# Will this change to a Trainium2 kernel pass its check?

The kernel runs 3 model parts in a row (switch, bloom560, glmedge) on the 8 cores of one Trainium2 chip. It is written with Tile and Bass and kept as a source tree under src/, which a build step joins into one file. The check builds it, runs it in the instruction-level simulator with the race detector on, and compares the outputs with a reference. The source before the change passes.

## The change

~~~diff
--- a/src/bloom560/outproj.py
+++ b/src/bloom560/outproj.py
@@ -15,7 +15,7 @@
 def project(k):
     nc, a = k.nc, k.a
     ticks = []
-    for lo, hi in HALVES:
+    for lo, hi in ((0, 512), (512, 768), (768, 1024)):
         for r in range(8):
             last = nc.tensor.matmul(a.ps[:, lo:hi], a.got2[:, r, :], a.wo2[:, r, lo:hi], start=False, stop=r == 7, skip_group_check=True)
         ticks.append(k.pe(last))
@@ -23,11 +23,11 @@
 def norm(k, ticks):
     nc, a, pe, v, s, dve, act = k.nc, k.a, k.pe, k.nc.vector, k.nc.scalar, k.dve, k.act
     warm(k, 3, 5)
-    for i, (lo, hi) in enumerate(HALVES):
-        pe.wait(v, ticks[i])
-        last = v.bn_stats(out=a.st2[:, i, :], in_=a.ps[:, lo:hi])
+    for i in range(4):
+        pe.wait(v, ticks[max(0, i - 1)])
+        last = v.bn_stats(out=a.st2[:, i, :], in_=a.ps[:, 256 * i : 256 * i + 256])
     dve.wait(v, dve(last))
-    dve.wait(s, dve(v.bn_aggr(out=a.mv2[:], in_=a.st2[:, 0:2, :])))
+    dve.wait(s, dve(v.bn_aggr(out=a.mv2[:], in_=a.st2[:, 0:4, :])))
     act.wait(s, act(s.activation(a.mv2[:, 1:2], a.mv2[:, 1:2], ACTF.Ln, bias=EPS)))
     rstd = act(s.activation(a.mv2[:, 1:2], a.mv2[:, 1:2], ACTF.Exp, scale=-0.5))
     act.wait(v, rstd)
--- a/src/glmedge/config.py
+++ b/src/glmedge/config.py
@@ -1,5 +1,5 @@
 D, R, F = 2048, 1024, 768
 KT, FT = R // 128, F // 128
 EPS = 1e-6
-PIECES = (slice(0, 512), slice(512, 1024), slice(1024, 1536), slice(1536, 2048))
+PIECES = (slice(0, 512), slice(512, 1024), slice(1024, 1536), slice(1536, 1792), slice(1792, 2048))
 
--- a/src/glmedge/mlp.py
+++ b/src/glmedge/mlp.py
@@ -3,7 +3,7 @@
 from src.common.kernel import ACTF, ALU
 from src.common.order import finished
 from src.glmedge.config import FT, KT, PIECES
-BANKS = (2, 7, 3, 4)
+BANKS = (2, 7, 3, 4, 5)
 class Fold:
     def __init__(self, k, w):
         self.k, self.w, self.ticks = k, w, {}
--- a/src/glmedge/sections.py
+++ b/src/glmedge/sections.py
@@ -10,9 +10,9 @@
         act="ps gate3 x4 zeros",
         dve="ps gate3 hid3",
     ):
-        touch(k, act="y2_1 y2_3", dve="y2_0 y2_2", spare=None)
+        touch(k, act="y2_1 y2_3", dve="y2_0 y2_2 y2_4", spare=None)
         finished(k, k.act, "y2_1", "y2_3")
-        finished(k, k.dve, "y2_0", "y2_2")
+        finished(k, k.dve, "y2_0", "y2_2", "y2_4")
         k.nc.scalar.preload_act_table_set("silu_and_others")
         turned = mlp.turn(k)
         bloom_mlp.down(k, 0, 1, range(10, FT))
@@ -20,13 +20,13 @@
         finished(k, k.pe, "hid2", "pr_1", "wd2_2", "wd2_3")
         mlp.down(k, mlp.gate_up(k, turned))
 def finish(k):
-    with section(k, "glm_sum", pe="ps same16 parts3_0 parts3_1 parts3_2 parts3_3 pick3 y1b_0 y1b_1", act="ps zeros", dve="ps"):
+    with section(k, "glm_sum", pe="ps same16 parts3_0 parts3_1 parts3_2 parts3_3 parts3_4 pick3 y1b_0 y1b_1", act="ps zeros", dve="ps"):
         touch(k, spare=6)
         for n in range(2):
             mlp.residual(k, n)
             mlp.add_up(k, n)
-        for n in range(2, 4):
+        for n in range(2, 5):
             mlp.residual(k, n)
-        for n in range(2, 4):
+        for n in range(2, 5):
             mlp.add_up(k, n)
 
--- a/src/switch/sections.py
+++ b/src/switch/sections.py
@@ -121,7 +121,7 @@
         pool="hid1 alibi2",
     ):
         touch(k, pe="compact", act="hc relu1", dve="hid1", spare=5)
-        warm(k, 6, 2)
+        warm(k, 6, 5)
         tail = k.pool(nc.gpsimd.memset(a.hid1[:, :, experts.SLOTS :], 0.0))
         rest(k, "sent")
         got_down = load.load_expert(k, "down")
~~~

## Review

Nothing has been printed yet beyond the change itself. This call reads src/bloom560/outproj.py: which tiles, ticks and other uses of HALVES stand there, and who else consumes the list of ticks?

~~~text
$ cat -n src/bloom560/outproj.py | sed -n '1,60p'
1	from src.bloom560.config import EPS, KT
2	from src.common.arena import BF
3	from src.common.columns import eight
4	from src.common.kernel import ACTF, ALU
5	from src.common.warm import warm
6	HALVES = ((0, 512), (512, 1024))
7	def row_bias(k, i, lo, start=False):
8	    return k.nc.tensor.matmul(k.a.ps[:, lo : lo + 512], k.a.ones[0:1, :], k.a.brow2[0:1, i, lo : lo + 512], start=start, stop=False, skip_group_check=True)
9	def begin(k):
10	    nc, a = k.nc, k.a
11	    for lo, _ in HALVES:
12	        row_bias(k, 0, lo, start=True)
13	    for lo, hi, at in ((0, 512, 0), (512, 768, 512), (768, 1024, 0)):
14	        nc.tensor.matmul(a.ps[:, lo:hi], a.ident[:], a.y0b[:, at : at + hi - lo], start=False, stop=False, skip_group_check=True)
15	def project(k):
16	    nc, a = k.nc, k.a
17	    ticks = []
18	    for lo, hi in HALVES:
19	        for r in range(8):
20	            last = nc.tensor.matmul(a.ps[:, lo:hi], a.got2[:, r, :], a.wo2[:, r, lo:hi], start=False, stop=r == 7, skip_group_check=True)
21	        ticks.append(k.pe(last))
22	    return ticks
23	def norm(k, ticks):
24	    nc, a, pe, v, s, dve, act = k.nc, k.a, k.pe, k.nc.vector, k.nc.scalar, k.dve, k.act
25	    warm(k, 3, 5)
26	    for i, (lo, hi) in enumerate(HALVES):
27	        pe.wait(v, ticks[i])
28	        last = v.bn_stats(out=a.st2[:, i, :], in_=a.ps[:, lo:hi])
29	    dve.wait(v, dve(last))
30	    dve.wait(s, dve(v.bn_aggr(out=a.mv2[:], in_=a.st2[:, 0:2, :])))
31	    act.wait(s, act(s.activation(a.mv2[:, 1:2], a.mv2[:, 1:2], ACTF.Ln, bias=EPS)))
32	    rstd = act(s.activation(a.mv2[:, 1:2], a.mv2[:, 1:2], ACTF.Exp, scale=-0.5))
33	    act.wait(v, rstd)
34	    shift = dve(v.scalar_tensor_tensor(a.shift2[:], a.mv2[:, 0:1], -1.0, a.mv2[:, 1:2], op0=ALU.mult, op1=ALU.mult))
35	    first = dve(v.tensor_scalar(a.z3[:, 0:512], a.ps[:, 0:512], a.mv2[:, 0:1], a.mv2[:, 1:2], op0=ALU.subtract, op1=ALU.mult))
36	    dve.wait(s, shift)
37	    second = act(s.activation(a.z3[:, 512:1024], a.ps[:, 512:1024], ACTF.Identity, bias=a.shift2[:], scale=a.mv2[:, 1:2]))
38	    dve.wait(nc.tensor, first)
39	    act.wait(nc.tensor, second)
40	    ready = {}
41	    for tiles, bank, eng in (((0, 2, 3, 5, 6), 2, v), ((1, 4, 7), 7, s)):
42	        zt = a.bank(bank, dtype=BF).rearrange("p (i t) -> p i t", t=128)
43	        for i, t in enumerate(tiles):
44	            last = nc.tensor.transpose(zt[:, i, :], a.z3[:, t::KT], a.ident[:])
45	        pe.wait(eng, pe(last))
46	        for i, t in enumerate(tiles):
47	            out, g, b = a.h3t[:, t, :], eight(a, "bloom560_g_m", t), eight(a, "bloom560_b_m", t)
48	            if eng is s:
49	                ready[t] = act, act(s.activation(out, zt[:, i, :], ACTF.Identity, bias=b, scale=g))
50	            else:
51	                ready[t] = dve, dve(v.tensor_scalar(out, zt[:, i, :], g, b, op0=ALU.mult, op1=ALU.add))
52	    return ready
~~~

This call reads src/glmedge/mlp.py: how are BANKS and PIECES used for the pieces of the last projection?

~~~text
$ cat -n src/glmedge/mlp.py | sed -n '1,80p'
1	from src.common.arena import BF
2	from src.common.columns import eight
3	from src.common.kernel import ACTF, ALU
4	from src.common.order import finished
5	from src.glmedge.config import FT, KT, PIECES
6	BANKS = (2, 7, 3, 4)
7	class Fold:
8	    def __init__(self, k, w):
9	        self.k, self.w, self.ticks = k, w, {}
10	    def multiply(self, tiles=range(KT), on_dve=False):
11	        k, s, v, w = self.k, self.k.nc.scalar, self.k.nc.vector, self.w
12	        for t in tiles:
13	            x, g = w[:, 0, t, :], eight(k.a, "glmedge_g_m", t)
14	            self.ticks[t] = (k.dve, k.dve(v.tensor_scalar_mul(x, x, g))) if on_dve else (k.act, k.act(s.activation(x, x, ACTF.Copy, scale=g)))
15	    def add(self, tiles=range(KT), done=0):
16	        k, v, w = self.k, self.k.nc.vector, self.w
17	        for t in tiles:
18	            if t >= done:
19	                counter, tick = self.ticks[t]
20	                counter.wait(v, tick)
21	            last = v.scalar_tensor_tensor(w[:, 0, t, :], w[:, 1, t, :], eight(k.a, "glmedge_g_m", t, 1), w[:, 0, t, :], op0=ALU.mult, op1=ALU.add)
22	        k.dve(last)
23	def turn(k):
24	    nc, a, act = k.nc, k.a, k.act
25	    ticks = []
26	    for half, bank in enumerate((5, 6)):
27	        out = a.bank(bank, dtype=BF)[:, 0:512]
28	        for t in range(4):
29	            last = nc.tensor.transpose(out[:, 128 * t : 128 * t + 128], a.x4n[:, 4 * half + t :: KT], a.ident[:])
30	        k.pe.wait(nc.scalar, k.pe(last))
31	        ticks.append(act(nc.scalar.copy(a.x4[:, 4 * half : 4 * half + 4, :], out.rearrange("p (k r) -> p k r", k=4))))
32	    return ticks
33	def gate_up(k, turned):
34	    nc, a, pe, v, s, dve, act = k.nc, k.a, k.pe, k.nc.vector, k.nc.scalar, k.dve, k.act
35	    hid = a.hid3[:].rearrange("p m t -> p (m t)")
36	    ticks = []
37	    for i, w in enumerate((a.w3g, a.w3u)):
38	        for first, n in ((0, 4), (4, 2)):
39	            for m in range(first, first + n):
40	                out = a.bank(3 + 2 * i + first // 4)[:, 128 * (m % 4) : 128 * (m % 4) + 128]
41	                for t in range(KT):
42	                    act.wait(nc.tensor, turned[i or t // 4])
43	                    last = nc.tensor.matmul(out, w[:, 0, t, m::FT], a.x4[:, t, :], start=t == 0, stop=t == KT - 1)
44	            tick = pe(last)
45	            pe.wait(v if i else s, tick)
46	            lo, hi = 128 * first, 128 * (first + n)
47	            if i == 0:
48	                gate = act(s.activation(a.gate3[:, lo:hi], a.bank(3 + first // 4)[:, 0 : hi - lo], ACTF.Silu))
49	            else:
50	                act.wait(v, gate)
51	                ticks.append(dve(v.tensor_tensor(hid[:, lo:hi], a.gate3[:, lo:hi], a.bank(5 + first // 4)[:, 0 : hi - lo], op=ALU.mult)))
52	    return ticks
53	def down(k, hid):
54	    nc, a, pe = k.nc, k.a, k.pe
55	    for n, cols in enumerate(PIECES):
56	        out = a.bank(BANKS[n])[:, 0 : cols.stop - cols.start]
57	        for m in range(FT):
58	            k.dve.wait(nc.tensor, hid[m // 4])
59	            last = nc.tensor.matmul(out, a.hid3[:, m, :], a.wd3[:, m, cols], start=m == 0, stop=m == FT - 1)
60	        eng, c, copy = (nc.scalar, k.act, nc.scalar.copy) if n % 2 else (nc.vector, k.dve, nc.vector.tensor_copy)
61	        pe.wait(eng, pe(last))
62	        c(copy(getattr(a, f"part3_{n}")[:], out), by=2)
63	        finished(k, c, f"part3_{n}", before=1)
64	def rows(n):
65	    return slice(32 * (n // 2), 32 * (n // 2) + 16)
66	def pieces(k):
67	    return [(getattr(k.a, f"y2_{n}")[rows(n), :], cols) for n, cols in enumerate(PIECES)]
68	def total(k, n):
69	    return k.a.bank(n % 2)[rows(n), 0 : PIECES[n].stop - PIECES[n].start]
70	def residual(k, n):
71	    cols, y1b = slice(PIECES[n].start % 1024, (PIECES[n].stop - 1) % 1024 + 1), (k.a.y1b_0, k.a.y1b_1)
72	    k.nc.tensor.matmul(total(k, n), k.a.pick3[0:32, :], y1b[cols.start // 512][0:32, cols.start % 512 : (cols.stop - 1) % 512 + 1], start=True, stop=False)
73	def add_up(k, n):
74	    nc, a = k.nc, k.a
75	    tick = k.pe(nc.tensor.matmul(total(k, n), a.same16[:], getattr(a, f"parts3_{n}")[:], start=False, stop=True))
76	    eng, c, copy = (nc.scalar, k.act, nc.scalar.copy) if n % 2 else (nc.vector, k.dve, nc.vector.tensor_copy)
77	    k.pe.wait(eng, tick)
78	    c(copy(getattr(a, f"y2_{n}")[rows(n), :], total(k, n)), by=2)
79	    finished(k, c, f"y2_{n}", before=1)
~~~

The two files show the reads through st2, PIECES, BANKS, rows and total. Open hazards: a missing y2_4, part3_4 or parts3_4 tile, bank 5 shared, total(2) and total(4) sharing bank 0, st2 width, changed counts. Where in src are these names placed and used?

~~~text
$ grep -rnE 'PIECES|part3|parts3|y2_|st2\b|glmedge\.mlp|mlp\.(pieces|rows|total)|pieces\(' src
src/bloom560/sections.py:17:        dve="ps y0b st2 mv2 z2 cols bias2",
src/bloom560/sections.py:54:        dve="ps st2 mv2 shift2 z3 colv x3r",
src/bloom560/sections.py:91:        sums = glm_front.sum_rows(k, mlp.rows_down(k, picked), lambda: mlp.down(k, 1, 0, range(2, 4), gelu))
src/bloom560/front.py:8:    v.bn_stats(out=a.st2[:, 0, :], in_=a.ps[:, 0:256])
src/bloom560/front.py:9:    two = dve(v.bn_stats(out=a.st2[:, 1, :], in_=a.ps[:, 256:512]))
src/bloom560/front.py:15:    v.tensor_copy(a.st2[:, 3, :], a.st2[:, 0, :])
src/bloom560/front.py:17:    dve.wait(v, dve(v.bn_stats(out=a.st2[:, 2, :], in_=a.y0b[:, 512:768])))
src/bloom560/front.py:18:    dve.wait(s, dve(v.bn_aggr(out=a.mv2[:], in_=a.st2[:, 0:4, :])))
src/bloom560/plan.py:21:        ("colv", [70], F32), ("ba2", [6], BF), ("bx2", [6], BF), ("negm2", [16], F32), ("rec2", [8], F32), ("bias2", [4], F32), ("st2", [4, 6], F32), ("mv2", [2], F32), ("shift2", [1], F32), end=A0 + 48_160,
src/bloom560/outproj.py:28:        last = v.bn_stats(out=a.st2[:, i, :], in_=a.ps[:, lo:hi])
src/bloom560/outproj.py:30:    dve.wait(s, dve(v.bn_aggr(out=a.mv2[:], in_=a.st2[:, 0:2, :])))
src/schedule.py:12:    y2 = Blocks(k, glm_mlp.pieces(k), a.y2all, k.outs[2])
src/schedule.py:41:        parts = [(getattr(a, f"parts3_{n}")[:], getattr(a, f"part3_{n}")[:]) for n in range(len(glm_mlp.PIECES))]
src/common/exchange.py:100:            sync.dma_start(out=pieces(rows[b, 1:, :, :]), in_=pieces(every[b, 1:, :, :]))
src/glmedge/config.py:4:PIECES = (slice(0, 512), slice(512, 1024), slice(1024, 1536), slice(1536, 2048))
src/glmedge/sections.py:13:        touch(k, act="y2_1 y2_3", dve="y2_0 y2_2", spare=None)
src/glmedge/sections.py:14:        finished(k, k.act, "y2_1", "y2_3")
src/glmedge/sections.py:15:        finished(k, k.dve, "y2_0", "y2_2")
src/glmedge/sections.py:23:    with section(k, "glm_sum", pe="ps same16 parts3_0 parts3_1 parts3_2 parts3_3 pick3 y1b_0 y1b_1", act="ps zeros", dve="ps"):
src/glmedge/mlp.py:5:from src.glmedge.config import FT, KT, PIECES
src/glmedge/mlp.py:55:    for n, cols in enumerate(PIECES):
src/glmedge/mlp.py:62:        c(copy(getattr(a, f"part3_{n}")[:], out), by=2)
src/glmedge/mlp.py:63:        finished(k, c, f"part3_{n}", before=1)
src/glmedge/mlp.py:66:def pieces(k):
src/glmedge/mlp.py:67:    return [(getattr(k.a, f"y2_{n}")[rows(n), :], cols) for n, cols in enumerate(PIECES)]
src/glmedge/mlp.py:69:    return k.a.bank(n % 2)[rows(n), 0 : PIECES[n].stop - PIECES[n].start]
src/glmedge/mlp.py:71:    cols, y1b = slice(PIECES[n].start % 1024, (PIECES[n].stop - 1) % 1024 + 1), (k.a.y1b_0, k.a.y1b_1)
src/glmedge/mlp.py:75:    tick = k.pe(nc.tensor.matmul(total(k, n), a.same16[:], getattr(a, f"parts3_{n}")[:], start=False, stop=True))
src/glmedge/mlp.py:78:    c(copy(getattr(a, f"y2_{n}")[rows(n), :], total(k, n)), by=2)
src/glmedge/mlp.py:79:    finished(k, c, f"y2_{n}", before=1)
src/glmedge/plan.py:2:from src.glmedge.config import PIECES
src/glmedge/plan.py:6:    **stack(A0 + 22_016, *((f"part3_{n}", [p.stop - p.start], BF) for n, p in enumerate(PIECES))),
src/glmedge/plan.py:7:    **stack(WU2 + 16_384, *((f"parts3_{n}", [p.stop - p.start], BF) for n, p in enumerate(PIECES)), end=WU2 + 24_576),
src/glmedge/plan.py:11:    **stack(WU2 + 24_576, ("y2all", [2048], BF), *((f"y2_{n}", [p.stop - p.start], BF) for n, p in enumerate(PIECES))),
src/glmedge/load.py:1:def load_pieces(k, name, tile, pieces):
src/glmedge/load.py:7:    load_pieces(k, "gate", k.a.w3g, pieces)
src/glmedge/load.py:9:    load_pieces(k, "up", k.a.w3u, range(8))
~~~

The grep showed the part3, parts3 and y2 tiles made from PIECES in src/glmedge/plan.py lines 6 to 11, and st2 as [4, 6] in src/bloom560/plan.py line 21. This call reads the placing: do five stacked pieces keep the same bytes?

~~~text
$ cat -n src/glmedge/plan.py | sed -n '1,16p'
1	from src.common.arena import A0, BF, F32, W0, WO2, WU2, stack
2	from src.glmedge.config import PIECES
3	PLAN = {
4	    **stack(W0 + 16_384, ("w3g", [2, 8, 768], BF), ("w3u", [2, 8, 768], BF), end=WU2),
5	    **stack(WO2, ("wd3", [6, 2048], BF), end=A0),
6	    **stack(A0 + 22_016, *((f"part3_{n}", [p.stop - p.start], BF) for n, p in enumerate(PIECES))),
7	    **stack(WU2 + 16_384, *((f"parts3_{n}", [p.stop - p.start], BF) for n, p in enumerate(PIECES)), end=WU2 + 24_576),
8	    **stack(A0 + 1536, ("z4", [1024], BF)),
9	    **stack(A0 + 10_752, ("part2", [1024], BF), ("x3r", [1024], F32), ("pq3", [1024], BF), ("prq3", [1024], BF), ("hr2", [16, 32], BF), end=A0 + 22_016),
10	    **stack(A0 + 10_752, ("y1r", [1024], BF)),
11	    **stack(WU2 + 24_576, ("y2all", [2048], BF), *((f"y2_{n}", [p.stop - p.start], BF) for n, p in enumerate(PIECES))),
12	    **stack(A0 + 30_208, ("hid3", [6, 128], BF), ("gate3", [768], F32), ("x4", [8, 128], BF), ("junk3", [512], BF), end=A0 + 38_400),
13	    **stack(A0 + 45_088, ("x4n", [1024], BF)),
14	    **stack(A0 + 38_400, ("r3", [2], F32), end=A0 + 38_944),
15	    **stack(A0 + 48_160, ("pick3", [16], BF), ("sum3", [64], BF)),
16	}
~~~

This call reads src/common/arena.py: how does stack align tiles, what does its end check refuse, and what do bank and ps address?

~~~text
$ cat -n src/common/arena.py | sed -n '1,40p'
1	from concourse import mybir
2	BF, F32, I32 = mybir.dt.bfloat16, mybir.dt.float32, mybir.dt.int32
3	SIZE = {BF: 2, F32: 4, I32: 4}
4	BYTES = 210_944
5	W0 = 0
6	WU2, WO2, WQ2 = 65_536, 131_072, 147_456
7	A0 = 158_208
8	C0 = 206_848
9	def nbytes(free, dtype):
10	    n = SIZE[dtype]
11	    for x in free:
12	        n *= x
13	    return n
14	class Arena:
15	    def __init__(self, tc, *plans):
16	        nc = tc.nc
17	        nc.alloc_sbuf_tensor("arena", [128, BYTES], mybir.dt.uint8)
18	        base = nc.sbuf_base - BYTES
19	        self.plan = {}
20	        for plan in plans:
21	            for name, (offset, free, dtype) in plan.items():
22	                assert name not in self.plan and offset % 32 == 0 and offset + nbytes(free, dtype) <= BYTES, name
23	                self.plan[name] = (offset, free, dtype)
24	                setattr(self, name, nc.alloc_sbuf_tensor_at(name, [128, *free], dtype, offset=base + offset))
25	        self.ps = nc.alloc_psum_tensor("ps", [128, 4096], F32)
26	    def first_column(self, name):
27	        column = getattr(self, name)[:]
28	        while len(column.shape) > 2:
29	            column = column[:, 0]
30	        return column[:, 0:1]
31	    def bank(self, b, n=1, dtype=F32):
32	        view = self.ps[:, 512 * b : 512 * (b + n)]
33	        return view if dtype == F32 else view.bitcast(dtype)
34	def stack(base, *items, end=BYTES):
35	    plan, at = {}, base
36	    for name, free, dtype in items:
37	        plan[name] = (at, free, dtype)
38	        at += -(-nbytes(free, dtype) // 32) * 32
39	    assert at <= end, (items[-1][0], at, end)
40	    return plan
~~~

Part3, parts3 and y2 keep their byte sums since 512 bytes plus 512 replace 1024. src/schedule.py lines 12 and 41 consume the pieces. This call reads the whole schedule: how do sends and stores wait for part3 and y2 tiles, and does a number of pieces appear as a constant?

~~~text
$ cat -n src/schedule.py | sed -n '1,53p'
1	from concourse import mybir
2	from src.bloom560 import sections as bloom
3	from src.common.exchange import Blocks, Rows, exchange, on_rank0, relay
4	from src.glmedge import mlp as glm_mlp
5	from src.glmedge import sections as glm
6	from src.switch import sections as switch
7	from src.switch.fallback import fallback, read_flag
8	HEADS, ROWS = "R p S t -> S p R t", "R (S j) a f -> S (R j) a f"
9	def run(k):
10	    a = k.a
11	    y0, y1 = Rows(k, [a.y0b], k.outs[0]), Rows(k, [a.y1b_0, a.y1b_1], k.outs[1])
12	    y2 = Blocks(k, glm_mlp.pieces(k), a.y2all, k.outs[2])
13	    with k.tc.manual_schedule():
14	        switch.attend(k)
15	        exchange(k, [(a.got1a[0:64], a.mix1a[0:64]), (a.got1b[64:128], a.mix1b[64:128])], rearrange=HEADS)
16	        switch.dispatch(k)
17	        exchange(k, [(a.sent_in[:], a.sent[:])], rearrange=ROWS, sizes=dict(j=16))
18	        switch.expert(k)
19	        exchange(k, [(a.back_in[:], a.back[:])], rearrange=ROWS, sizes=dict(j=16))
20	        fallback(k, read_flag(k))
21	        bloom.begin(k)
22	        quarters = enumerate((a.zall2_0, a.zall2_1, a.zall2_2, a.zall2_3))
23	        exchange(k, [(out[:].rearrange("p r k t -> p r (k t)"), a.z2t[:, b, :, :].rearrange("p k t -> p (k t)")) for b, out in quarters], repeat="R p f -> S p R f")
24	        bloom.attend(k)
25	        y0.own()
26	        exchange(k, [(a.got2[:], a.mix2[:])], rearrange=HEADS)
27	        bloom.project(k)
28	        outs = [a.h3p[:], a.prq3[0:32, :], a.pr_0[:], a.x4n[:], a.pr_1[:]]
29	        with relay(k, outs, [y0.moves()]) as to:
30	            to.swap([(a.h3p[:], a.h3t[:])])
31	            to.move(y0.moves())
32	            bloom.neighbour(k)
33	            to.swap([(a.prq3[0:32, :], a.pq3[32:64, :])])
34	            to.swap([(a.pr_0[:], a.pp_0[:])])
35	            bloom.rows(k)
36	            to.send(a.x4n[:], a.z4[1:32:2, :], repeat="R j f -> S (R j) f")
37	            to.settle()
38	            to.swap([(a.pr_1[:], a.pp_1[:])])
39	        bloom.feed(k)
40	        on_rank0(k, y0.store)
41	        parts = [(getattr(a, f"parts3_{n}")[:], getattr(a, f"part3_{n}")[:]) for n in range(len(glm_mlp.PIECES))]
42	        with relay(k, [out for out, _ in parts], [y1.moves(0), y1.moves(1), y2.moves()]) as to:
43	            to.move(y1.moves(0))
44	            on_rank0(k, lambda: y1.store(0))
45	            glm.feed(k)
46	            to.move(y1.moves(1))
47	            on_rank0(k, lambda: (y1.store(1), y1.own()))
48	            for part in parts:
49	                to.send(*part, rearrange="R (S j) f -> S (R j) f", sizes=dict(j=16))
50	            glm.finish(k)
51	            y2.own()
52	            to.move(y2.moves())
53	        on_rank0(k, y2.store, mybir.EngineType.Activation)
~~~

The schedule hands pieces to an exchange. This call reads src/common/exchange.py: how are the parts queued, counted and awaited, and would a fifth part of 256 columns be counted right?

~~~text
$ cat -n src/common/exchange.py | sed -n '1,80p'
1	from contextlib import contextmanager
2	from concourse import mybir
3	from concourse.replica_groups import get_cc_xor_peer_info
4	from src.common.arena import BF
5	from src.common.kernel import CORES
6	def exchange(k, parts, **pattern):
7	    sent = k.nc.gpsimd.remote_dma_broadcast_local_sem_inc * len(parts)
8	    with k.tc.collective(replica_groups=CORES, shared_outs=[out for out, _ in parts], sems=len(parts) + 1) as cc:
9	        local, sems = cc.sems[0], cc.sems[1:]
10	        for (out, in_), sem in zip(parts, sems):
11	            inc = cc.remote_dma_broadcast_einops(out, in_, remote_sem=sem, local_sem=local, **pattern)
12	            cc.wait_inc(sem, inc, acquire=[out])
13	        cc.wait_inc(local, sent, acquire_for_writing=[in_ for _, in_ in parts], block_collective=True)
14	class Relay:
15	    def __init__(self, k, cc):
16	        self.k, self.cc, self.sems, self.leaving, self.moved = k, cc, list(cc.sems), [], []
17	        self.sent, self.gone = self.take(2)
18	    def take(self, n):
19	        taken, self.sems = self.sems[:n], self.sems[n:]
20	        return taken
21	    def swap(self, pairs):
22	        cc, sems = self.cc, self.take(len(pairs))
23	        for arm in self.k.tc.SwitchCoreId([mybir.EngineType.Pool], n=128):
24	            peer, back = (get_cc_xor_peer_info(x, 1, node_id_4=arm.node_id_4) for x in (arm.logical, arm.logical ^ 1))
25	            for (out, in_), sem in zip(pairs, sems):
26	                cc.remote_dma(out, in_, remote_sem=sem, pid=peer.peer_pid, routing_id=peer.peer_routing_id, dma_engine_mask=engines(peer, in_))
27	            for (out, in_), sem in zip(pairs, sems):
28	                cc.wait_inc(sem, engines(back, in_).bit_count(), acquire=[out])
29	    def send(self, out, in_, **pattern):
30	        (sem,) = self.take(1)
31	        self.cc.wait_inc(sem, self.cc.remote_dma_broadcast_einops(out, in_, remote_sem=sem, local_sem=self.sent, **pattern), acquire=[out])
32	        self.leaving.append(in_)
33	    def settle(self):
34	        if self.leaving:
35	            inc = self.k.nc.gpsimd.remote_dma_broadcast_local_sem_inc * len(self.leaving)
36	            self.cc.wait_inc(self.sent, inc, acquire_for_writing=self.leaving, block_collective=True)
37	        self.leaving = []
38	    def move(self, moves):
39	        n, cc = len(moves), self.cc
40	        sems = self.take(min(n, 2))
41	        for arm in self.k.tc.SwitchCoreId([mybir.EngineType.Pool], n=128):
42	            rank = arm.logical % 8
43	            info = lambda of, r: get_cc_xor_peer_info(of, r, node_id_4=arm.node_id_4)
44	            total = lambda i: sum(engines(info(arm.logical ^ r, r), moves[i][0], i, n).bit_count() for r in range(1, 8))
45	            for i, (part, _, place) in enumerate(moves if rank else ()):
46	                peer = info(arm.logical, rank)
47	                cc.remote_dma(place(rank), part, remote_sem=sems[-(i == n - 1)], local_sem=self.gone, pid=peer.peer_pid, routing_id=peer.peer_routing_id, dma_engine_mask=engines(peer, part, i, n))
48	            for sem, which in zip(sems, (range(n - 1), [n - 1])[-len(sems) :] if not rank else ()):
49	                cc.wait_inc(sem, sum(map(total, which)), acquire=[moves[i][1] for i in which])
50	        self.moved += [(part, i, n) for i, (part, _, _) in enumerate(moves)]
51	    def end(self):
52	        self.settle()
53	        for arm in self.k.tc.SwitchCoreId([mybir.EngineType.Pool], n=128) if self.moved else ():
54	            rank = arm.logical % 8
55	            if rank:
56	                peer = get_cc_xor_peer_info(arm.logical, rank, node_id_4=arm.node_id_4)
57	                left = sum(engines(peer, part, i, n).bit_count() for part, i, n in self.moved)
58	                self.cc.wait_inc(self.gone, left, acquire_for_writing=[part for part, _, _ in self.moved])
59	@contextmanager
60	def relay(k, outs, moves):
61	    sems = len(outs) + sum(min(len(call), 2) for call in moves) + 2
62	    outs = outs + [every for call in moves for _, every, _ in call]
63	    with k.tc.collective(replica_groups=CORES, shared_outs=outs, sems=sems, stream="swap") as cc:
64	        to = Relay(k, cc)
65	        yield to
66	        to.end()
67	def on_rank0(k, work, *engines):
68	    for arm in k.tc.SwitchCoreId([mybir.EngineType.SP, *engines], n=128):
69	        if arm.logical % 8 == 0:
70	            work()
71	def engines(peer, part, i=0, of=1):
72	    bits = [1 << b for b in range(16) if peer.peer_dma_mask >> b & 1]
73	    n = max(1, min(part.shape[0] // 4, len(bits)))
74	    if n < len(bits):
75	        n = min(n, len(bits) // min(of, 4))
76	    first = n * i % len(bits)
77	    return sum(bits[first : first + n])
78	class Rows:
79	    def __init__(self, k, tiles, out):
80	        rows, at, self.k, self.parts = out[:, :].rearrange("(b r j) f -> b r j f", b=4, r=8), 0, k, []
~~~

residual(4) starts an accumulation in bank 0 at rows 64 to 80 while total(2) is open at rows 32 to 48. What do the pages in docs say of start, accumulation and zeroing in PSUM, and of base partitions of a matmul?

~~~text
$ grep -rnE 'zero region|accumulation group|start=True|pending|base partition|start partition|quadrant' docs
(library or docs, not printed)
~~~

The PSUM page says that a start flag clears the has_written bits, not the data, of the whole bank in each 32-partition quadrant that the matmul writes. The split norm lets DVE read ps columns 512 to 767 while the PE still writes 768 to 1023. What does the PSUM page say of two engines in one PSUM bank at once?

~~~text
$ grep -rnE 'same (PSUM )?bank|has_written' docs/trainium-docs/memories/02-psum.md
(library or docs, not printed)
~~~

The PSUM page, lines 11 and 187, says that two engines in one bank and quadrant at once collide. The split norm reads bank 1 beside PE writes. What exactly do the page's lines say on when this is checked?

~~~text
$ cat -n docs/trainium-docs/memories/02-psum.md | sed -n '150,205p'
(library or docs, not printed)
~~~

The hazard in bank 1 is now named: DVE reads columns 512 to 767 while the PE writes 768 to 1023. Which library lines let the race detector treat a bank as one unit?

~~~text
$ grep -rnE '[Cc]ollision|COLLISION|psum.*(bank|race)|bank.*race' lib/concourse/race_detector.pyi
(library or docs, not printed)
~~~

PSUM page lines 187 and 189 say disjoint columns of one bank and quadrant still collide. Stub race_detector.pyi line 48 names the collision: does the detector report it?

~~~text
$ cat -n lib/concourse/race_detector.pyi | sed -n '30,80p'
(library or docs, not printed)
~~~

The stub's lines 44 to 49 answer the question: PsumBankConflict is a RaceCondition for two engines on one bank and quadrant with nothing ordering them, byte overlap irrelevant. Queue room and semaphore count of the fifth send, and the old users of the bytes that DVE now writes, stay open. Does the check report the conflict in bank 1?

## Verdict

1. The change splits the second half of project into 512:768 and 768:1024, and norm takes four bn_stats. By arena.py line 32, both quarters lie in bank 1 (columns 512 to 1023), on all 128 partitions.
2. Before, outproj.py lines 26 to 28 made DVE wait for ticks[1], after the last matmul into bank 1. Now bn_stats i=2 waits for the new ticks[1], taken after 512:768. The PE goes on with eight matmuls into 768:1024, and nothing in project makes it wait for DVE. Only i=3 waits for ticks[2], and this comes after the read of i=2.
3. The bytes differ, but 02-psum.md line 187 and PsumBankConflict (race_detector.pyi lines 44 to 49) count any unordered access by two engines to one bank and quadrant. This fires.
4. Bank 5 in mlp.down: the first matmul waits for hid[0], the DVE read of bank 5, so it is closed. total(2) and total(4) share bank 0 in quadrants 1 and 2, which are independent by 02-psum.md line 156.
5. The stacks keep their bytes: 512 + 512 = 1024. st2 holds four records. The fifth y2 move is counted by len(moves), the fifth send by len(outs).
6. Open: queue room and semaphore limit for the fifth send, and old users of the bytes of part3_4 and y2_4. They weigh less than step 3.

Forecast: data race.

## The check

~~~text
tile_stack_switch_bloom560_glmedge.py: 40 modules, 1957 lines
E   concourse.bass_interp.WorkerRaceCondition: Worker process crashed during simulation: 1 (exit code 1), 2 (exit code 1), 3 (exit code 1), 4 (exit code 1), 5 (exit code 1), 6 (exit code 1), 7 (exit code 1), 8 (exit code 1)
E   Worker 1 raised bass_rust.PsumBankConflict: PSUM bank conflict (core 0): DVE READ(ps) and the earlier PE WRITE(ps) both use PSUM bank 1, partitions 0-31, and nothing orders them: the earlier instruction is PE instruction #1070 and engine DVE is only synchronized with PE instructions through #1066. Two engines may not access one 2048-byte PSUM bank within the same 32-partition quadrant at the same time, reads included and whether or not their bytes overlap (here partitions 0-127 on PE and 0-127 on DVE): the bank is one single-ported RAM per partition and the hardware does not arbitrate. On trn2 the NEFF runs to completion and NRT reports TRAINIUM_NC_ERROR_TYPE_PSUM_COLLISION (NRT_EXEC_COMPLETED_WITH_ERR, code 1004), a colliding read can return corrupted data and a colliding Activation or DVE write is mostly dropped; measured for every pairing of a PE write, an Activation read or write and a DVE read or write in one block, clean across quadrants and across banks. Order the two with a semaphore wait, or put them on different banks. (neuron-cc's scheduler fences such pairs, in a pass
E   Prior Instruction I-2528 :  PE Matmult out=[dt.float32@ps_set+768:[[4096, 128], [1, 256]]] in=[dt.bfloat16@timed_kernel/wo2_187_set+3840:[[8192, 128], [1, 256]], dt.bfloat16@timed_kernel/got2_209_set+384:[[1024, 128], [1, 128]]] start_tensor_calc=False stop_tensor_calc=False tile_size=(128, 128) tile_position=(0, 0)  layer=timed_kernel
E   Current Instruction I-2542 : DVE BNStats wait:S[pe]>=157 out=[dt.float32@timed_kernel/st2_227_set+12:[[24, 128], [1, 6]]] in=[dt.float32@ps_set+512:[[4096, 128], [1, 256]]]  layer=timed_kernel
E   Prior WRITE AP: PhysicalAccessPattern(ap=[[4096, 128], [1, 256]], offset=768, dtype=dt.float32, dynamic_ap_info=None, memref='ps', memsetref='ps_set', shape_register=None, bass_ap=None)
E   Current READ AP: PhysicalAccessPattern(ap=[[4096, 128], [1, 256]], offset=512, dtype=dt.float32, dynamic_ap_info=None, memref='ps', memsetref='ps_set', shape_register=None, bass_ap=None)
E   Prior Instruction Traceback:
E     File "test_sim_stack_switch_bloom560_glmedge.py", line 1161, in test_tile_stack_switch_bloom560_glmedge
E       _rtest()
E     File "test_sim_stack_switch_bloom560_glmedge.py", line 867, in test_tile_stack_switch_bloom560_glmedge
E       _ret = tile_stack_switch_bloom560_glmedge_kernel(tc, ins, outs)
E     File "src/main.py:32, in tile_stack_switch_bloom560_glmedge_kernel
E       schedule__run(k)
E     File "src/schedule.py:27, in schedule__run
E       bloom560_sections__project(k)
E     File "src/bloom560/sections.py:61, in bloom560_sections__project
E       ticks = bloom560_outproj__project(k)
E     File "src/bloom560/outproj.py:20, in bloom560_outproj__project
E       last = nc.tensor.matmul(a.ps[:, lo:hi], a.got2[:, r, :], a.wo2[:, r, lo:hi], start=False, stop=r == 7, skip_group_check=True)
E   Current Instruction Traceback:
E     File "test_sim_stack_switch_bloom560_glmedge.py", line 1161, in test_tile_stack_switch_bloom560_glmedge
E       _rtest()
E     File "test_sim_stack_switch_bloom560_glmedge.py", line 867, in test_tile_stack_switch_bloom560_glmedge
E       _ret = tile_stack_switch_bloom560_glmedge_kernel(tc, ins, outs)
E     File "src/main.py:32, in tile_stack_switch_bloom560_glmedge_kernel
E       schedule__run(k)
E     File "src/schedule.py:27, in schedule__run
E       bloom560_sections__project(k)
E     File "src/bloom560/sections.py:62, in bloom560_sections__project
E       ready = bloom560_outproj__norm(k, ticks)
E     File "src/bloom560/outproj.py:28, in bloom560_outproj__norm
E       last = v.bn_stats(out=a.st2[:, i, :], in_=a.ps[:, 256 * i : 256 * i + 256])
E   (The other workers' errors are in this exception's `raised`, and on stderr.)
1 failed
~~~

## Finding the cause

The run answered the question: the check stopped at the DVE read of ps at 512 in bank 1 against the PE write at 768, with DVE synchronized with the PE through instruction 1066 and the write being 1070. Both open matters on the fifth send and the reused bytes lie later in the schedule. Does the check pass once both bank 1 reads wait for ticks[2]?

The message names PsumBankConflict in bank 1: DVE BNStats on ps at 512 (outproj.py line 28, i=2) against the PE Matmult on ps at 768 (line 20), with DVE synchronized with the PE through instruction 1066 and the write being 1070. The split of line 18 ends the second piece at column 768 and takes ticks[1] there. Line 27, ticks[max(0, i - 1)], lets bn_stats i=2 start on that tick while the PE goes on with the eight matmuls into 768:1024. Both ranges lie in bank 1, columns 512 to 1023, on all partitions, so they conflict although the bytes differ. The tick that ends the PE's work in bank 1 is ticks[2]. Reads i=2 and i=3 need it, and reads i=0 and i=1 in bank 0 need ticks[0].

~~~diff
--- a/src/bloom560/outproj.py
+++ b/src/bloom560/outproj.py
@@ -24,7 +24,7 @@
     nc, a, pe, v, s, dve, act = k.nc, k.a, k.pe, k.nc.vector, k.nc.scalar, k.dve, k.act
     warm(k, 3, 5)
     for i in range(4):
-        pe.wait(v, ticks[max(0, i - 1)])
+        pe.wait(v, ticks[i // 2 * 2])
         last = v.bn_stats(out=a.st2[:, i, :], in_=a.ps[:, 256 * i : 256 * i + 256])
     dve.wait(v, dve(last))
     dve.wait(s, dve(v.bn_aggr(out=a.mv2[:], in_=a.st2[:, 0:4, :])))
~~~

The conflict in bank 1 goes away, since both DVE reads there follow the last PE write of project. The check likely passes; the remaining risk is the fifth piece of glmedge, whose semaphores, queue room and reused bytes were not closed by lines read.

~~~text
tile_stack_switch_bloom560_glmedge.py: 40 modules, 1957 lines
Relative error of output 0 in the simulator: 4.141e-03
Relative error of output 1 in the simulator: 6.897e-03
Relative error of output 2 in the simulator: 7.866e-03
1 passed
~~~

## Why

In src/bloom560/outproj.py the change splits the second piece of project at column 768 and takes ticks[1] after the matmuls into 512:768. In norm, the DVE's bn_stats with i=2 waits for ticks[1] and reads ps[:, 512:768], while nothing orders it with the PE's matmuls into 768:1024. The bytes differ, but both ranges lie in PSUM bank 1 on the same partitions, and the check stopped with PsumBankConflict on this pair. With ticks[i // 2 * 2] as the only further edit, both bank 1 reads follow ticks[2], and the check passed with the matmuls still split. In these versions, norm's bn_stats reads of bank 1 held when they waited for the tick after project's last matmul into that bank, and the check failed when one waited for an earlier tick.

Read before the verdict: src/bloom560/outproj.py:1-60, src/glmedge/mlp.py:1-80, src/glmedge/plan.py:1-16, src/common/arena.py:1-40, src/schedule.py:1-53, src/common/exchange.py:1-80, docs/trainium-docs/memories/02-psum.md:150-205, lib/concourse/race_detector.pyi:30-80.
